# Will this change to a Trainium2 kernel pass its check?

The kernel runs 4 model parts in a row (aimv2, gmlpb, mamba370, rnnt) on the 8 cores of one Trainium2 chip. It is written with Tile and Bass and kept as a source tree under src/, which a build step joins into one file. The check builds it, runs it in the instruction-level simulator with the race detector on, and compares the outputs with a reference. The source before the change passes.

## The change

~~~diff
--- a/src/aimv2/attend.py
+++ b/src/aimv2/attend.py
@@ -6,11 +6,12 @@
         self.k, self.scores, self.banks, self.acc = k, scores, banks, acc
         self.freed, self.read, self.exp, self.slot, self.turn = {}, {}, {}, {}, 0
         self.acc_free = self.mix_free = 0
-    def weights(self, b, g):
+    def weights(self, b, g, between=lambda j: None):
         k, nc, (r0, cnt), (c0, n) = self.k, self.k.nc, GROUPS[g], BLOCKS[b]
         for j in range(cnt):
             k.act.hold(nc.tensor, self.freed.get(j, 0))
             nc.tensor.matmul(self.banks[j][:, 0:n], k["kT"][:, 128 * (r0 + j):128 * (r0 + j) + 128], k["qT"][:, c0:c0 + n], start=True, stop=False)
+            between(j)
         k.act.hold(nc.tensor, self.scores.row_count[b])
         for j in range(cnt):
             row = slice(32 * j, 32 * j + 1)
@@ -25,7 +26,7 @@
     def products(self, b, g, between):
         k, nc, (r0, cnt), nt = self.k, self.k.nc, GROUPS[g], BLOCKS[b][1] // 128
         if g == 0:
-            k.dve.hold(nc.tensor, self.acc_free)
+            k.act.hold(nc.tensor, self.acc_free)
         for r in range(r0, r0 + cnt):
             k.act.hold(nc.tensor, self.exp[b, r])
             s = self.slot[b, r]
@@ -39,15 +40,15 @@
         k.pe.hold(nc.vector, self.last_product)
         for h in range(nt // 2):
             k.dve(nc.vector.reciprocal(k["rinv"][:, 4 * b + 2 * h:4 * b + 2 * h + 2], self.acc[h][:].rearrange("p (t f) -> p t f", t=2)[:, :, 128]))
-        k.dve.hold(nc.vector)
-        k.pe.hold(nc.vector, self.mix_free)
+        k.dve.hold(nc.scalar)
+        k.pe.hold(nc.scalar, self.mix_free)
         for t in range(nt):
             out = self.acc[t // 2][:, 256 * (t % 2):256 * (t % 2) + 128]
-            last = nc.vector.tensor_scalar(k["mixn"][:, t, :], out, k["rinv"][:, 4 * b + t:4 * b + t + 1], None, ALU.mult)
-        self.acc_free = k.dve(last)
+            last = nc.scalar.activation(k["mixn"][:, t, :], out, ACT.Copy, scale=k["rinv"][:, 4 * b + t:4 * b + t + 1])
+        self.acc_free = k.act(last)
     def place(self, b):
         k, nc, nt = self.k, self.k.nc, BLOCKS[b][1] // 128
-        k.dve.hold(nc.tensor, self.acc_free)
+        k.act.hold(nc.tensor, self.acc_free)
         bank = self.scores.ring.take(nc.tensor)
         ps = bank[:].bitcast(BF16)
         for t in range(nt):
--- a/src/aimv2/attention.py
+++ b/src/aimv2/attention.py
@@ -8,7 +8,8 @@
 from src.common.dims import LN_EXP
 from src.common.feed import Feed, warm
 from src.common.flips import flip_out
-from src.common.section import finished, section
+from src.common.lanes import Ring
+from src.common.section import behind, finished, section
 from src.gmlpb.position import permute
 PIECES = (0, 0, 0, 3, 3, 3, 3, 3, 4, 4)
 def attention(k):
@@ -28,6 +29,7 @@
         view = gains(k, ga, k.bank[2])
         warm(k, k.bank[7], 8)
         feed, scaled = Feed(), {}
+        scores = Scores(k, k.bank[6:8], norm.copied)
         def between(i):
             if i == 0:
                 flip_out(k, k["ga"][:].unsqueeze(1), *view)
@@ -43,39 +45,46 @@
             if i == 7:
                 feed.add(project(k, 0, 1, norm, k.bank[2], scaled[0]), project(k, 1, 1, norm, k.bank[3], scaled[1]))
             feed.take(PIECES[i])
+            if i > 6:
+                scores.step()
         norm.run(between)
         own = own_rows(k, k.io[XT + 4])
         k.pool.hold(nc.gpsimd, k.pool(nc.gpsimd.memset(k["h0"][:], 0.0)))
         rows = vectors.load(k, k.io[XT + 5])
         k.stream.issue("up4")
         feed.add(project(k, 0, 2, norm, k.bank[2], scaled[0]), project(k, 1, 2, norm, k.bank[3], scaled[1]))
+        for n in (0, 0, 1, 0, 0, 1) + (0,) * 8:
+            feed.take()
+            if (1, 1) in norm.copied:
+                scores.step(n, 0)
         feed.drain()
-        k.act.hold(nc.tensor)
-        k.dve.hold(nc.tensor)
-        scores = Scores(k, k.bank[0:2])
         attend = Attend(k, scores, [k.bank[b] for b in (2, 3, 6, 7)], k.bank[4:6])
         feed.add(values(k, 1, norm, k.bank[5], scaled[2]), values(k, 2, norm, k.bank[4], scaled[2]))
         while feed.take():
-            scores.step(2, 0)
+            scores.step(1, 0)
         scores.step(12, 0)
         k.act.hold(nc.tensor)
+        k.dve.hold(nc.tensor)
+        scores.ring = Ring(k.bank[0:2])
         k.pe.hold(nc.gpsimd)
         permute(k)
         k.stream.issue("wzv")
         attend.weights(0, 0)
         for b in range(3):
-            for g in range(3):
-                if g < 2:
-                    attend.weights(b, g + 1)
-                elif b < 2:
-                    attend.weights(b + 1, 0)
-                if g == 0 and b:
-                    placed = attend.place(b - 1)
-                attend.products(b, g, lambda r: scores.step(1 + r % 2, b + 1))
+            attend.weights(b, 1, lambda j: scores.step(j % 2, b + 1))
+            if b:
+                placed = attend.place(b - 1)
+            attend.products(b, 0, lambda r: scores.step(1, b + 1))
+            attend.weights(b, 2, lambda j: scores.step(j % 2, b + 1))
+            attend.products(b, 1, lambda r: scores.step(2, b + 1))
+            attend.products(b, 2, lambda r: scores.step(1, b + 1))
+            if b < 2:
+                attend.weights(b + 1, 0)
             attend.normalize(b)
         end = attend.place(2)
         finished(k, "send1a", (k.dve, placed))
         finished(k, "send1b", (k.dve, end))
         finished(k, list(vectors.PLAN), (k.io[XT + 5], rows))
         finished(k, ["xo_0", "xo_1", "gm_0", "gm_1"], (k.io[XT + 4], own))
+        behind(k)
 
--- a/src/aimv2/dense.py
+++ b/src/aimv2/dense.py
@@ -8,7 +8,7 @@
 from src.gmlpb.loads import constants
 from src.gmlpb.position import Turn
 from src.mamba370 import weights
-ISSUE = {1: "down01", 2: "win1", 3: "win0", 5: "wout1", 6: "down11", 7: "down12"}
+ISSUE = {1: "down01", 2: "win1", 3: "win0", 5: "wout1"}
 def dense(k):
     nc = k.nc
     with section(k, "aimv2_dense"):
@@ -59,8 +59,7 @@
         dense_in.gelu_first(k, counts, banks)
         for _ in range(2):
             turned = turn.copy(nc.vector, k.dve)
-        k.stream.issue("mwo01")
-        last = warm(k, k.bank[4], 18)
+        last = warm(k, k.bank[4], 9)
         finished(k, ["wposT", "bank0", "bank1"], turned, (k.pe, last))
         finished(k, "bank2", (k.act, done[2]), (k.pe, last))
 
--- a/src/aimv2/norm.py
+++ b/src/aimv2/norm.py
@@ -1,37 +1,28 @@
-from src.aimv2.config import DIM, TILES
+from src.aimv2.config import TILES
 from src.aimv2.loads import x_tile
 from src.aimv2.plan import XN, XT
 from src.common.dims import ACT, ALU
 from src.common.flips import flip, flip_out
 from src.common.norms import rstd
-ON_DVE = (1, 3, 6, 9)
+ON_ACT = (4, 7)
 ROOTS = ((0, 1), (1, 3), (3, 5), (5, 7), (7, 9), (9, 10))
 class Norm:
     def __init__(self, k, banks):
         self.k, self.ready, self.freed, self.turned, self.banks = k, {}, {}, {}, banks
-        self.drained, self.square_count, self.root, self.copied, self.junk_free = {}, {}, {}, {}, {}
+        self.drained, self.root, self.copied, self.squared = {}, {}, {}, 0
     def load(self, i):
         if i >= XT:
             self.k.dve.hold(self.k.nc.sync, self.freed[i - XT])
         x_tile(self.k, i)
         self.ready[i] = self.k.io[i % XT].n
     def square(self, i):
-        k, nc, xt = self.k, self.k.nc, self.k[f"xt{i % XT}"]
-        junk, mean = k["junk0" if i in ON_DVE else "junk1"], k["stats1"][:, 0, i:i + 1]
-        if i in ON_DVE:
-            k.io[i % XT].hold(nc.vector, self.ready[i])
-            k.dve.hold(nc.vector, self.junk_free.get(k.dve, 0))
-            c = self.junk_free[k.dve] = k.dve(nc.vector.scalar_tensor_tensor(junk[:], xt[:], 1 / DIM, xt[:], ALU.mult, ALU.mult, accum_out=mean))
-            self.square_count[i] = (k.dve, c)
-        else:
-            k.io[i % XT].hold(nc.scalar, self.ready[i])
-            k.act.hold(nc.scalar, self.junk_free.get(k.act, 0))
-            c = self.junk_free[k.act] = k.act(nc.scalar.activation(junk[:], xt[:], ACT.Square, scale=1 / 32, accum_out=mean))
-            self.square_count[i] = (k.act, c)
+        k, nc, xt, st = self.k, self.k.nc, self.k[f"xt{i % XT}"], self.k["stats1"]
+        k.io[i % XT].hold(nc.scalar, self.ready[i])
+        k.act.hold(nc.scalar, self.squared)
+        self.squared = k.act(nc.scalar.activation(k["junk"][:], xt[:], ACT.Square, scale=1 / 32, accum_out=st[:, 0, i:i + 1]))
         for lo, hi in ROOTS:
             if i == hi - 1:
-                st, wait = k["stats1"], [self.square_count[t] for t in range(lo, hi)]
-                c = rstd(k, st[:, 1, lo:hi], st[:, 0, lo:hi], wait)
+                c = rstd(k, st[:, 1, lo:hi], st[:, 0, lo:hi], [(k.act, self.squared)])
                 self.root.update({t: c for t in range(lo, hi)})
     def scale(self, i):
         k, nc = self.k, self.k.nc
@@ -42,10 +33,19 @@
         self.freed[i] = k.dve(nc.vector.tensor_scalar(k[f"xn{i % XN}"][:], k[f"xt{i % XT}"][:], k["stats1"][:, 1, i:i + 1], None, ALU.mult))
     def turn(self, i):
         k = self.k
-        k.dve.hold(k.nc.tensor, max(self.freed[i], self.drained.get(i - 2, 0)))
+        k.dve.hold(k.nc.tensor, self.freed[i])
+        self.wait(k.nc.tensor, i - 2)
         self.view, self.turned[i] = flip(k, self.banks[i % 2], k[f"xn{i % XN}"], 128, 8)
     def drain(self, i):
-        self.drained[i] = flip_out(self.k, self.k["hT"][:, :, 128 * i:128 * i + 128], self.view, self.turned[i])
+        k, out = self.k, self.k["hT"][:, :, 128 * i:128 * i + 128]
+        if i in ON_ACT:
+            k.pe.hold(k.nc.scalar, self.turned[i])
+            self.drained[i] = (k.act, k.act(k.nc.scalar.copy(out, self.view)))
+        else:
+            self.drained[i] = (k.dve, flip_out(k, out, self.view, self.turned[i]))
+    def wait(self, engine, tile):
+        for lane in (self.k.dve, self.k.act):
+            lane.hold(engine, max((c for t, (at, c) in self.drained.items() if at is lane and t <= tile), default=0))
     def run(self, between):
         for i in range(3):
             self.square(i)
--- a/src/aimv2/plan.py
+++ b/src/aimv2/plan.py
@@ -1,5 +1,5 @@
 from src.aimv2.config import DIM, T
-from src.common.arena import EXTRA, RECV
+from src.common.arena import CONST, EXTRA, RECV
 from src.common.arena import WORK as W
 from src.common.dims import ABC, BF16, D, F32, OWN
 XT, XN, PT = 5, 4, 8
@@ -12,8 +12,7 @@
     "garows": (W + 34400, [8, 128], BF16),
     "ga": (W + 34400 + 256, [128, 8], F32),
     "stats1": (W + 34688, [128, 2, 16], F32),
-    "junk0": (W + 34816, [128, DIM], BF16),
-    "junk1": (W + 36864, [128, DIM], BF16),
+    "junk": (W + 34816, [128, DIM], BF16),
     **{f"xn{i}": (W + 38912 + 2048 * i, [128, DIM], BF16) for i in range(XN)},
     **{f"xt{i}": (W + 47104 + 2048 * i, [128, DIM], BF16) for i in range(XT)},
     **{f"pT{i}": (W + 38912 + 1024 * i, [128, 512], BF16) for i in range(PT)},
@@ -23,9 +22,9 @@
     "mixn": (W + 50176, [128, 4, 128], BF16),
     "send1a": (W + 57344, [128, 8, ABC], BF16),
     "send1b": (EXTRA + 6144, [128, 8, D], BF16),
-    "mx": (W + 53760, [128, 10, 4], F32),
-    "nm": (W + 53920, [128, 10], F32),
-    "rinv": (W + 53984, [128, 12], F32),
+    "mx": (CONST + 5216, [128, 10, 4], F32),
+    "nm": (CONST + 5376, [128, 10], F32),
+    "rinv": (CONST + 5440, [128, 12], F32),
     "recv1a": (RECV, [128, 8, ABC], BF16),
     "recv1b": (RECV + 1536, [128, 8, D], BF16),
     "x1_0": (W, [ABC, DIM], F32),
--- a/src/aimv2/qkv.py
+++ b/src/aimv2/qkv.py
@@ -16,18 +16,18 @@
     for kt in range(8):
         if kt == 0:
             scaled[0].hold(nc.tensor, scaled[1])
-            k.dve.hold(nc.tensor, norm.drained[tile])
-            k.act.hold(nc.tensor, norm.copied.get(i, 0))
+            norm.wait(nc.tensor, tile)
+            k.act.hold(nc.tensor, norm.copied.get((i, chunk - 1), 0))
         last = nc.tensor.matmul(bank[:, 0:n], k["wqkv"][:, kt, i, :], k["hT"][:, kt, c0:c0 + n], start=kt == 0, stop=kt == 7)
         if kt == 7:
             k.pe.hold(nc.scalar, k.pe(last))
-            norm.copied[i] = k.act(nc.scalar.copy(k["qk"[i] + "T"][:, c0:c0 + n], bank[:, 0:n]))
+            norm.copied[i, chunk] = k.act(nc.scalar.copy(k["qk"[i] + "T"][:, c0:c0 + n], bank[:, 0:n]))
         if kt % 2:
             yield
 def values(k, g, norm, bank, scaled):
     nc, (r0, cnt) = k.nc, VTILES[g]
     scaled[0].hold(nc.tensor, scaled[1])
-    k.dve.hold(nc.tensor, norm.drained[min(9, r0 + cnt - 1)])
+    norm.wait(nc.tensor, r0 + cnt - 1)
     for r in range(cnt):
         for kt in range(8):
             cols = slice(128 * (r0 + r), 128 * (r0 + r) + 128)
--- a/src/aimv2/scores.py
+++ b/src/aimv2/scores.py
@@ -2,9 +2,9 @@
 from src.common.dims import ALU, AX
 from src.common.lanes import Ring
 class Scores:
-    def __init__(self, k, banks):
-        self.k, self.ring, self.row_count, self.used = k, Ring(banks), {}, {}
-        self.todo = [(b, t, j) for b, (c0, n) in enumerate(BLOCKS) for t in range(c0 // 128, (c0 + n) // 128) for j in range(3)]
+    def __init__(self, k, banks, copied):
+        self.k, self.ring, self.copied, self.row_count, self.used = k, Ring(banks), copied, {}, {}
+        self.todo = [(b, t, j) for b, (c0, n) in enumerate(BLOCKS) for j in range(3) for t in range(c0 // 128, (c0 + n) // 128)]
     def step(self, count=1, block=None):
         k, nc = self.k, self.k.nc
         for _ in range(count):
@@ -12,6 +12,7 @@
                 return
             b, t, j = self.todo.pop(0)
             c0, n = BLOCKS[j]
+            k.act.hold(nc.tensor, max(self.copied[0, b], self.copied[1, j]))
             bank = self.ring.take(nc.tensor)
             k.pe.hold(nc.vector, k.pe(nc.tensor.matmul(bank[:, 0:n], k["qT"][:, 128 * t:128 * t + 128], k["kT"][:, c0:c0 + n], start=True, stop=True)))
             self.ring.give((k.dve, k.dve(nc.vector.tensor_reduce(k["mx"][:, t, j:j + 1], bank[:, 0:n], AX.X, ALU.max))))
--- a/src/common/consts.py
+++ b/src/common/consts.py
@@ -9,6 +9,7 @@
     "row": (CONST + 1920, [1, 512], BF16),
     "eps": (CONST + 2944, [128, 1], F32),
     "fold": (CONST + 2976, [128, 128], F32),
+    "scrap": (CONST + 5184, [128, 1], F32),
     "fold4": (CONST + 4672, [128, 128], F32),
 }
 def build(k):
--- a/src/common/kit.py
+++ b/src/common/kit.py
@@ -18,6 +18,7 @@
         self.bank = Banks(self)
         self.plan = {n: p for plan in plans for n, p in plan.items()}
         self.kept, self.used = {}, None
+        self.core = tc.nc.sync.partition_id()
         self.pe, self.act, self.dve, self.pool = self.engine_lanes = [Lane(tc, n) for n in ("pe", "act", "dve", "pool")]
         self.io = [Lane(tc, f"io{i}") for i in range(11)]
         self.lanes = [*self.engine_lanes, *self.io]
--- a/src/common/outputs.py
+++ b/src/common/outputs.py
@@ -1,7 +1,7 @@
 from src.common import exchange
 from src.common.dims import A, AB, ABC, BF16, CORES, D, SEQ
 def on_first(k):
-    return k.tc.If(k.nc.sync.partition_id() == 0)
+    return k.tc.If(k.core == 0)
 def gather(k, *sources):
     out = [k.nc.dram_tensor(name, [CORES, *t.shape], BF16) for name, t in sources]
     exchange.send(k, *[(g[:], t, "R p f -> S R p f") for g, (_, t) in zip(out, sources)])
--- a/src/common/section.py
+++ b/src/common/section.py
@@ -18,4 +18,11 @@
 def finished(k, names, *at):
     for n in [names] if isinstance(names, str) else names:
         k.early[n] = at
+def behind(k):
+    t = k["scrap"]
+    k.dve(k.nc.vector.memset(t[0:1, 0:1], 0.0))
+    k.act(k.nc.scalar.copy(t[32:33, 0:1], k["eps"][32:33, :]))
+    if k.pool.n:
+        k.pool.hold(k.nc.gpsimd)
+        k.pool(k.nc.gpsimd.memset(t[64:65, 0:1], 0.0))
 
--- a/src/gmlpb/dense_out.py
+++ b/src/gmlpb/dense_out.py
@@ -23,6 +23,6 @@
         finished(k, "y1", (dve, c))
         warm(k, k.bank[4], 8)
         finished(k, "send4", (dve, norm_in(k, c, k.bank[6])))
-        warm(k, k.bank[4], 18)
+        warm(k, k.bank[4], 12)
         tap_diagonals(k)
 
--- a/src/gmlpb/spatial.py
+++ b/src/gmlpb/spatial.py
@@ -1,6 +1,6 @@
 from src.common.dims import ABC
 from src.common.feed import warm
-from src.common.section import finished, section
+from src.common.section import behind, finished, section
 from src.gmlpb.config import TILE
 def spatial(k):
     nc, pe = k.nc, k.pe
@@ -21,5 +21,6 @@
         finished(k, "send3", copied[2], copied[3])
         for b in range(4):
             finished(k, f"bank{b}", (pe, pe.n), copied[b])
-        warm(k, k.bank[4], 12)
+        behind(k)
+        warm(k, k.bank[4], 10)
 
--- a/src/mamba370/loads.py
+++ b/src/mamba370/loads.py
@@ -1,8 +1,7 @@
 import concourse.bass as bass
 ALL = slice(None)
 def _zv(k):
-    pid = k.nc.sync.partition_id()
-    wu = k.ins["mamba370_w_u"][:, bass.ds(pid * 256, 256)]
+    wu = k.ins["mamba370_w_u"][:, bass.ds(k.core * 256, 256)]
     return [((ALL, 0), k.ins["mamba370_w_z"].rearrange("(k p) n -> p k n", p=128)), ((ALL, 1), wu.rearrange("(k p) n -> p k n", p=128))]
 def _pg(k):
     return [((ALL, ALL, slice(0, 256)), k.ins["mamba370_w_u"][:, 2048:2304].rearrange("(k p) n -> p k n", p=128)),
--- a/src/mamba370/project.py
+++ b/src/mamba370/project.py
@@ -47,9 +47,9 @@
         self.last[self.turned % 2] = n = k.dve(k.nc.vector.scalar_tensor_tensor(out, th[:], 1.0, bank[:], ALU.add, ALU.mult))
         self.turned += 1
         return n
-def steps(k, project, bank):
+def steps_in(k, project, bank):
     nc, act, dve, pe = k.nc, k.act, k.dve, k.pe
-    hf, xb, ab, dt, run = (k[n] for n in ("hf", "xb", "ab", "dt", "run"))
+    hf, xb, ab = (k[n] for n in ("hf", "xb", "ab"))
     pe.hold(nc.vector, project.dense(bank, DT, 4))
     c = dve(nc.vector.tensor_scalar(xb[:], bank[0:4, :], hf[:, 0:1], None, ALU.add))
     dve.hold(nc.scalar, c)
@@ -57,8 +57,11 @@
     act.hold(nc.scalar)
     act(nc.scalar.activation(ab[:], ab[:], ACT.Exp, scale=-1.0))
     act.hold(nc.scalar)
-    c = act(nc.scalar.activation(ab[:], ab[:], ACT.Ln, bias=1.0))
-    act.hold(nc.vector, c)
+    return act(nc.scalar.activation(ab[:], ab[:], ACT.Ln, bias=1.0))
+def steps_sum(k, ready):
+    nc, dve = k.nc, k.dve
+    hf, xb, ab, dt, run = (k[n] for n in ("hf", "xb", "ab", "dt", "run"))
+    k.act.hold(nc.vector, ready)
     dve(nc.vector.scalar_tensor_tensor(dt[:], xb[:], 0.0, ab[:], ALU.max, ALU.add))
     dve.hold(nc.vector)
     dve(nc.vector.tensor_scalar(xb[:], dt[:], hf[:, 1:2], -1.0, ALU.mult, ALU.mult))
--- a/src/mamba370/sequence.py
+++ b/src/mamba370/sequence.py
@@ -1,56 +1,65 @@
-from src.common.feed import warm
-from src.common.section import finished, section
+from src.aimv2.down import down_first
+from src.common.feed import Feed, warm
+from src.common.section import behind, finished, section
 from src.mamba370 import link
 from src.mamba370.mix import Mix
-from src.mamba370.project import Project, in_order, steps
+from src.mamba370.project import Project, in_order, steps_in, steps_sum
 EXP = "exp_and_others"
 def sequence(k):
     nc = k.nc
     with section(k, "mamba_sequence"):
         p = Project(k, k.bank[1:3], k.bank[3:5])
+        feed = Feed(down_first(k, 1, k.bank[0], 2))
         for lane, c in in_order(k):
             lane.hold(nc.tensor, c)
-        ran = steps(k, p, k.bank[0])
+        start = steps_in(k, p, k.bank[0])
         k.pe.hold(nc.sync)
         k.stream.issue("mwo10")
         nc.scalar.preload_act_table_set(EXP)
-        p.tile(2, nc.scalar, k.act)
+        p.tile(2, nc.vector, k.dve)
         p.tile(3, nc.vector, k.dve)
         p.tile(0, nc.scalar, k.act)
+        ran = steps_sum(k, start)
         p.conv(2)
         p.tile(1, nc.scalar, k.act)
         p.conv(3)
-        mix = Mix(k, k.bank[5:7], link.columns(k, ran, k.bank[0]))
+        mix = Mix(k, k.bank[5:7], link.columns(k, ran, k.bank[7]))
         mix.spread(0, ran)
+        p.conv(0)
         mix.fade(0)
-        p.conv(0)
-        got, copied = link.links(k, [(k.dve, max(p.u[3], mix.columns)), *p.evac.values()], [k.bank[1], k.bank[2], k.bank[0]])
+        mix.spread(1, ran)
         p.conv(1)
-        mix.spread(1, ran)
+        got, copied = link.links(k, [(k.dve, p.u[3]), *p.evac.values()], [k.bank[1], k.bank[2], k.bank[0]])
+        vd = link.values(k, p.u[1], k.bank[7])
         mix.fade(1)
-        vd = link.values(k, p.u[1], k.bank[7])
-        mix.join(0)
-        mix.acc = k.bank[3:5]
         k.dve.hold(nc.tensor, got)
         k.act.hold(nc.tensor, copied)
         p.gate(0, k.bank[1])
+        mix.join(0)
+        feed.take(3)
+        mix.acc = k.bank[3:5]
         k.dve.hold(nc.tensor, p.u[1])
         mix.product(0, vd)
         mix.spread(2, ran)
         mix.join(1)
+        mix.fade(2)
         p.gate(1, k.bank[2])
         k.stream.release("wf", k.pe, k.pe.n)
-        mix.fade(2)
+        feed.take(2)
         mix.product(1, vd)
         mix.spread(3, ran)
+        mix.join(2)
         first = mix.finish(0, nc.gpsimd, k.pool)
-        mix.join(2)
         mix.fade(3)
+        feed.take(2)
         mix.product(2, vd)
         mix.join(3)
+        feed.take(2)
         mix.product(3, vd)
         end = mix.finish(1, nc.vector, k.dve)
         finished(k, "send5", (k.dve, end), (k.pool, first))
+        behind(k)
         k.stream.issue("mwo11")
-        warm(k, k.bank[0], 14)
+        feed.drain()
+        warm(k, k.bank[1], 6)
 
--- a/src/rnnt/last.py
+++ b/src/rnnt/last.py
@@ -1,7 +1,7 @@
-from src.aimv2.down import down_first, down_rest
+from src.aimv2.down import down_rest
 from src.common.dims import LN_EXP, SIGMOID
 from src.common.feed import Feed
-from src.common.section import finished, section
+from src.common.section import behind, finished, section
 from src.mamba370 import own
 from src.rnnt.drive import drive
 from src.rnnt.loads import biases
@@ -20,18 +20,18 @@
         nc.scalar.preload_act_table_set(SIGMOID)
         first.drain()
         ready = k.dve.n
-        k.stream.issue("mwo11")
         k.io[2].hold(nc.tensor, rows)
         ready = drive(k, ready)
         k.io[2].hold(nc.vector, rows)
         k.pool.hold(nc.vector, padded)
         k.stream.issue("rup0")
         k.stream.issue("rdn0")
-        rest = Feed(own.w_out(k, 1, gained, lambda: None, k.bank[1]), down_first(k, 1, k.bank[7], 2), down_rest(k, k.bank[0]))
+        rest = Feed(own.w_out(k, 1, gained, lambda: None, k.bank[1]), down_rest(k, k.bank[0]))
         end = loop(k, ready, rest)
         rest.drain()
         k.stream.issue("rdn1")
         nc.scalar.preload_act_table_set(LN_EXP)
         end = mlp(k, end)
         finished(k, "y3", (k.dve, end))
+        behind(k)
 
--- a/src/rnnt/loop.py
+++ b/src/rnnt/loop.py
@@ -41,7 +41,7 @@
             act(nc.scalar.activation((rg if bank is a else zg)[:], bank[:, 128:256] if bank is a else bank[:, 0:128], ACT.Sigmoid))
         if i + 1 < STEPS:
             drive_part(k, i + 1)
-        feed.take(3)
+        feed.take(2)
         act.hold(nc.vector, act.n - 1)
         dve(nc.vector.tensor_tensor(rn[:], rg[:], a[:, 0:128], ALU.mult))
         dve.hold(nc.vector)
--- a/src/schedule.py
+++ b/src/schedule.py
@@ -39,12 +39,13 @@
     y1, = outputs.gather(k, ("y1_all", k["y1"][:]))
     sequence(k)
     exchange.send(k, (k["recv5"][:], k["send5"][:], "R p S f l -> S p R f l"))
+    first, = outputs.gather(k, ("y0_first", k["y0_0"][:]))
     last(k)
     outputs.store(k, outs[1], y1, ABC)
     y2, = outputs.gather(k, ("y2_all", k["y2"][:]))
+    rest, = outputs.gather(k, ("y0_rest", k["y0_1"][:]))
+    outputs.store(k, outs[0], first, ABC)
     outputs.store(k, outs[2], y2, AB)
-    first, rest = outputs.gather(k, ("y0_first", k["y0_0"][:]), ("y0_rest", k["y0_1"][:]))
-    outputs.store(k, outs[0], first, ABC)
     outputs.store_last(k, outs[0], rest)
     outputs.store_halves(k, outs[3], outputs.gather_halves(k, k["y3"]))
 
~~~

## Review

The change imports Ring from src/common/lanes.py. What do hold, give and take wait for in Lane and Ring?

~~~text
$ cat -n src/common/lanes.py | sed -n '1,31p'
1	class Lane:
2	    def __init__(self, tc, name):
3	        self.sem, self.n, self.seen = tc.alloc_semaphore(name), 0, {}
4	    def restart(self):
5	        self.n, self.seen = 0, {}
6	    def __call__(self, inst, by=1):
7	        inst.then_inc(self.sem, by)
8	        self.n += by
9	        return self.n
10	    def dma(self, inst):
11	        return self(inst, 16)
12	    def hold(self, engine, count=None):
13	        count = self.n if count is None else count
14	        if count > self.seen.get(engine.engine, 0):
15	            engine.wait_ge(self.sem, count)
16	            self.seen[engine.engine] = count
17	class Ring:
18	    def __init__(self, items):
19	        self.items, self.turn = list(items), -1
20	        self.credit = [None] * len(self.items)
21	    def restart(self):
22	        self.credit = [None] * len(self.items)
23	    def take(self, *engines):
24	        self.turn += 1
25	        credit = self.credit[self.turn % len(self.items)]
26	        for lane, count in credit or ():
27	            for engine in engines:
28	                lane.hold(engine, count)
29	        return self.items[self.turn % len(self.items)]
30	    def give(self, *credit, back=0):
31	        self.credit[(self.turn - back) % len(self.items)] = credit
~~~

The change places new tensors from CONST + 5184 on. Where do CONST, EXTRA, RECV and WORK appear in src/, and which tensors lie at neighbouring offsets?

~~~text
$ grep -rnE 'CONST|EXTRA|RECV|WORK' src
src/main.py:3:from src.common.consts import PLAN as CONSTS
src/main.py:24:    k = Kit(tc, ins, outs, [CONSTS, VECTORS, AIMV2, GMLPB, MAMBA, RNNT])
src/aimv2/plan.py:2:from src.common.arena import EXTRA, RECV
src/aimv2/plan.py:3:from src.common.arena import WORK as W
src/aimv2/plan.py:25:    "send1b": (EXTRA + 6144, [128, 8, D], BF16),
src/aimv2/plan.py:29:    "recv1a": (RECV, [128, 8, ABC], BF16),
src/aimv2/plan.py:30:    "recv1b": (RECV + 1536, [128, 8, D], BF16),
src/common/arena.py:5:CONST = 0
src/common/arena.py:6:RECV = 6 * KB
src/common/arena.py:7:WORK = 22 * KB
src/common/arena.py:11:EXTRA = RING + SLOT * SLOTS
src/common/consts.py:1:from src.common.arena import CONST
src/common/consts.py:4:    "ident": (CONST, [128, 128], BF16),
src/common/consts.py:5:    "ones": (CONST + 256, [128, 128], BF16),
src/common/consts.py:6:    "causal": (CONST + 512, [128, 128], BF16),
src/common/consts.py:7:    "identf": (CONST + 768, [128, 128], F32),
src/common/consts.py:8:    "sel": (CONST + 1280, [128, STEPS, 32], BF16),
src/common/consts.py:9:    "row": (CONST + 1920, [1, 512], BF16),
src/common/consts.py:10:    "eps": (CONST + 2944, [128, 1], F32),
src/common/consts.py:11:    "fold": (CONST + 2976, [128, 128], F32),
src/common/consts.py:12:    "fold4": (CONST + 4672, [128, 128], F32),
src/common/vectors.py:2:from src.common.arena import CONST
src/common/vectors.py:8:    "rows": (CONST + 3488, [ROWS, 128], BF16),
src/common/vectors.py:9:    "cols": (CONST + 3744, [128, ROWS], F32),
src/common/vectors.py:10:    "urows": (CONST + 4032, [16, 96], BF16),
src/common/vectors.py:11:    "ucols": (CONST + 4224, [96, 16], F32),
src/common/vectors.py:12:    "skip": (CONST + 4288, [128, 2], BF16),
src/common/vectors.py:13:    "hdt": (CONST + 4320, [4, 8], BF16),
src/common/vectors.py:14:    "hf": (CONST + 4352, [4, 8], F32),
src/common/vectors.py:15:    "h0": (CONST + 4384, [128, 128], BF16),
src/common/vectors.py:16:    "ghalf": (CONST + 4640, [128, 4], F32),
src/gmlpb/plan.py:1:from src.common.arena import EXTRA, RECV
src/gmlpb/plan.py:2:from src.common.arena import WORK as W
src/gmlpb/plan.py:5:WPP = [W + 12352, W + 13888, W + 16640, W + 18176, *(EXTRA + 1536 * i for i in range(4))]
src/gmlpb/plan.py:21:    "recv2": (RECV + 2560, [ABC, CORES, 192], BF16),
src/gmlpb/plan.py:22:    "recv3": (RECV + 5632, [ABC, CORES, 2, ABC], BF16),
src/mamba370/plan.py:1:from src.common.arena import EXTRA, RECV
src/mamba370/plan.py:2:from src.common.arena import WORK as W
src/mamba370/plan.py:11:    "recv4": (RECV + 8704, [128, CORES, 4, AB], BF16),
src/mamba370/plan.py:16:    "xb": (EXTRA, [4, T], F32),
(45 lines in all)
~~~

The first lines show that fold4 ends at 4672 + 512 = 5184, where scrap begins, and mx, nm and rinv end at 5440 + 48 = 5488, under RECV at 6144. Open: score readiness, Ring hand-over, attend's moved engine, mamba ordering. What does attention.py do in full?

~~~text
$ cat -n src/aimv2/attention.py | sed -n '1,80p'
1	from src.aimv2.attend import Attend
2	from src.aimv2.loads import own_rows, qkv_weight
3	from src.aimv2.norm import Norm
4	from src.aimv2.plan import XT
5	from src.aimv2.qkv import gains, project, scale_weight, values
6	from src.aimv2.scores import Scores
7	from src.common import vectors
8	from src.common.dims import LN_EXP
9	from src.common.feed import Feed, warm
10	from src.common.flips import flip_out
11	from src.common.section import finished, section
12	from src.gmlpb.position import permute
13	PIECES = (0, 0, 0, 3, 3, 3, 3, 3, 4, 4)
14	def attention(k):
15	    nc = k.nc
16	    with section(k, "aimv2_attention"):
17	        norm = Norm(k, k.bank[0:2])
18	        nc.scalar.preload_act_table_set(LN_EXP)
19	        norm.load(0)
20	        ga, w = k.io[XT], k.io[XT + 1:]
21	        ga.dma(nc.sync.dma_start(out=k["garows"][:], in_=k.ins["aimv2_g_a"].rearrange("(k p) -> k p", p=128)))
22	        norm.load(1)
23	        norm.load(2)
24	        norm.load(3)
25	        qkv_weight(k, 0, w[0])
26	        norm.load(4)
27	        qkv_weight(k, 1, w[1])
28	        view = gains(k, ga, k.bank[2])
29	        warm(k, k.bank[7], 8)
30	        feed, scaled = Feed(), {}
31	        def between(i):
32	            if i == 0:
33	                flip_out(k, k["ga"][:].unsqueeze(1), *view)
34	            if i == 1:
35	                scaled[0] = (k.dve, scale_weight(k, 0, w[0], nc.vector, k.dve))
36	            if i == 3:
37	                scaled[1] = (k.dve, scale_weight(k, 1, w[1], nc.vector, k.dve))
38	                qkv_weight(k, 2, w[2])
39	                scaled[2] = (k.pool, scale_weight(k, 2, w[2], nc.gpsimd, k.pool))
40	                feed.add(project(k, 0, 0, norm, k.bank[2], scaled[0]), project(k, 1, 0, norm, k.bank[3], scaled[1]))
41	            if i == 6:
42	                feed.add(values(k, 0, norm, k.bank[4], scaled[2]))
43	            if i == 7:
44	                feed.add(project(k, 0, 1, norm, k.bank[2], scaled[0]), project(k, 1, 1, norm, k.bank[3], scaled[1]))
45	            feed.take(PIECES[i])
46	        norm.run(between)
47	        own = own_rows(k, k.io[XT + 4])
48	        k.pool.hold(nc.gpsimd, k.pool(nc.gpsimd.memset(k["h0"][:], 0.0)))
49	        rows = vectors.load(k, k.io[XT + 5])
50	        k.stream.issue("up4")
51	        feed.add(project(k, 0, 2, norm, k.bank[2], scaled[0]), project(k, 1, 2, norm, k.bank[3], scaled[1]))
52	        feed.drain()
53	        k.act.hold(nc.tensor)
54	        k.dve.hold(nc.tensor)
55	        scores = Scores(k, k.bank[0:2])
56	        attend = Attend(k, scores, [k.bank[b] for b in (2, 3, 6, 7)], k.bank[4:6])
57	        feed.add(values(k, 1, norm, k.bank[5], scaled[2]), values(k, 2, norm, k.bank[4], scaled[2]))
58	        while feed.take():
59	            scores.step(2, 0)
60	        scores.step(12, 0)
61	        k.act.hold(nc.tensor)
62	        k.pe.hold(nc.gpsimd)
63	        permute(k)
64	        k.stream.issue("wzv")
65	        attend.weights(0, 0)
66	        for b in range(3):
67	            for g in range(3):
68	                if g < 2:
69	                    attend.weights(b, g + 1)
70	                elif b < 2:
71	                    attend.weights(b + 1, 0)
72	                if g == 0 and b:
73	                    placed = attend.place(b - 1)
74	                attend.products(b, g, lambda r: scores.step(1 + r % 2, b + 1))
75	            attend.normalize(b)
76	        end = attend.place(2)
77	        finished(k, "send1a", (k.dve, placed))
78	        finished(k, "send1b", (k.dve, end))
79	        finished(k, list(vectors.PLAN), (k.io[XT + 5], rows))
80	        finished(k, ["xo_0", "xo_1", "gm_0", "gm_1"], (k.io[XT + 4], own))
~~~

In attend.py, the multiplication into mixn in normalize moves to nc.scalar. Who waits for freed, read, slot, acc_free and mix_free there?

~~~text
$ cat -n src/aimv2/attend.py | sed -n '1,67p'
1	from src.aimv2.config import BLOCKS, CLASSES, GROUPS, SCALE
2	from src.aimv2.plan import PT
3	from src.common.dims import A, ACT, ALU, BF16, CORES, STEPS
4	class Attend:
5	    def __init__(self, k, scores, banks, acc):
6	        self.k, self.scores, self.banks, self.acc = k, scores, banks, acc
7	        self.freed, self.read, self.exp, self.slot, self.turn = {}, {}, {}, {}, 0
8	        self.acc_free = self.mix_free = 0
9	    def weights(self, b, g):
10	        k, nc, (r0, cnt), (c0, n) = self.k, self.k.nc, GROUPS[g], BLOCKS[b]
11	        for j in range(cnt):
12	            k.act.hold(nc.tensor, self.freed.get(j, 0))
13	            nc.tensor.matmul(self.banks[j][:, 0:n], k["kT"][:, 128 * (r0 + j):128 * (r0 + j) + 128], k["qT"][:, c0:c0 + n], start=True, stop=False)
14	        k.act.hold(nc.tensor, self.scores.row_count[b])
15	        for j in range(cnt):
16	            row = slice(32 * j, 32 * j + 1)
17	            last = nc.tensor.matmul(self.banks[j][:, 0:n], k["ones"][row, :], k[f"nmb{b % 2}"][row, 0:n], start=False, stop=True)
18	        self.scores.used[b] = c = k.pe(last)
19	        for j in range(cnt):
20	            s = self.turn % PT
21	            k.pe.hold(nc.scalar, max(c, self.read.get(s, 0)))
22	            self.freed[j] = self.exp[b, r0 + j] = k.act(nc.scalar.activation(k[f"pT{s}"][:, 0:n], self.banks[j][:, 0:n], ACT.Exp, scale=SCALE))
23	            self.slot[b, r0 + j] = s
24	            self.turn += 1
25	    def products(self, b, g, between):
26	        k, nc, (r0, cnt), nt = self.k, self.k.nc, GROUPS[g], BLOCKS[b][1] // 128
27	        if g == 0:
28	            k.dve.hold(nc.tensor, self.acc_free)
29	        for r in range(r0, r0 + cnt):
30	            k.act.hold(nc.tensor, self.exp[b, r])
31	            s = self.slot[b, r]
32	            for t in range(nt):
33	                out = self.acc[t // 2][:, 256 * (t % 2):256 * (t % 2) + 129]
34	                last = nc.tensor.matmul(out, k[f"pT{s}"][:, 128 * t:128 * t + 128], k["v"][:, r, 0:129], start=r == 0 and t % 2 == 0, stop=r == 9 and t % 2 == 1, skip_group_check=True)
35	            self.read[s] = self.last_product = k.pe(last)
36	            between(r)
37	    def normalize(self, b):
38	        k, nc, nt = self.k, self.k.nc, BLOCKS[b][1] // 128
39	        k.pe.hold(nc.vector, self.last_product)
40	        for h in range(nt // 2):
41	            k.dve(nc.vector.reciprocal(k["rinv"][:, 4 * b + 2 * h:4 * b + 2 * h + 2], self.acc[h][:].rearrange("p (t f) -> p t f", t=2)[:, :, 128]))
42	        k.dve.hold(nc.vector)
43	        k.pe.hold(nc.vector, self.mix_free)
44	        for t in range(nt):
45	            out = self.acc[t // 2][:, 256 * (t % 2):256 * (t % 2) + 128]
46	            last = nc.vector.tensor_scalar(k["mixn"][:, t, :], out, k["rinv"][:, 4 * b + t:4 * b + t + 1], None, ALU.mult)
47	        self.acc_free = k.dve(last)
48	    def place(self, b):
49	        k, nc, nt = self.k, self.k.nc, BLOCKS[b][1] // 128
50	        k.dve.hold(nc.tensor, self.acc_free)
51	        bank = self.scores.ring.take(nc.tensor)
52	        ps = bank[:].bitcast(BF16)
53	        for t in range(nt):
54	            last = nc.tensor.transpose(ps[:, 128 * t:128 * t + 128], k["mixn"][:, t, :], k["ident"][:])
55	        self.mix_free = k.pe(last)
56	        k.pe.hold(nc.vector, self.mix_free)
57	        for blk, lo, cols, name, core, cores, off, w in CLASSES:
58	            if blk == b:
59	                out, cells = k[name][:, core:core + cores, off:off + w], ps[:, lo:lo + cols]
60	                if w == A:
61	                    out, cells = out.rearrange("p c (i j) -> p c i j", i=STEPS), cells.rearrange("p (i c j) -> p c i j", i=STEPS, c=CORES)
62	                else:
63	                    cells = cells.rearrange("p (c l) -> p c l", l=w)
64	                last = nc.vector.tensor_copy(out, cells)
65	        c = k.dve(last)
66	        self.scores.ring.give((k.dve, c))
67	        return c
~~~

When is row_count set with the new order of todo, and what does the transposition of the maxima use?

~~~text
$ cat -n src/aimv2/scores.py | sed -n '1,37p'
1	from src.aimv2.config import BLOCKS
2	from src.common.dims import ALU, AX
3	from src.common.lanes import Ring
4	class Scores:
5	    def __init__(self, k, banks):
6	        self.k, self.ring, self.row_count, self.used = k, Ring(banks), {}, {}
7	        self.todo = [(b, t, j) for b, (c0, n) in enumerate(BLOCKS) for t in range(c0 // 128, (c0 + n) // 128) for j in range(3)]
8	    def step(self, count=1, block=None):
9	        k, nc = self.k, self.k.nc
10	        for _ in range(count):
11	            if not self.todo or block is not None and self.todo[0][0] > block:
12	                return
13	            b, t, j = self.todo.pop(0)
14	            c0, n = BLOCKS[j]
15	            bank = self.ring.take(nc.tensor)
16	            k.pe.hold(nc.vector, k.pe(nc.tensor.matmul(bank[:, 0:n], k["qT"][:, 128 * t:128 * t + 128], k["kT"][:, c0:c0 + n], start=True, stop=True)))
17	            self.ring.give((k.dve, k.dve(nc.vector.tensor_reduce(k["mx"][:, t, j:j + 1], bank[:, 0:n], AX.X, ALU.max))))
18	            if not self.todo or self.todo[0][0] > b:
19	                self.close(b)
20	    def close(self, b):
21	        k, nc, (c0, n) = self.k, self.k.nc, BLOCKS[b]
22	        t0, cnt = c0 // 128, n // 128
23	        k.dve.hold(nc.vector)
24	        k.dve(nc.vector.tensor_reduce(k["nm"][:, t0:t0 + cnt], k["mx"][:, t0:t0 + cnt, 0:3], AX.X, ALU.max, negate=True))
25	        k.dve.hold(nc.vector)
26	        if b:
27	            k.pe.hold(nc.vector, self.used["diag"])
28	        for t in range(cnt):
29	            last = nc.vector.tensor_scalar(k["diag"][:, t, :], k["ident"][:], k["nm"][:, t0 + t:t0 + t + 1], None, ALU.mult)
30	        k.dve.hold(nc.tensor, k.dve(last))
31	        bank = self.ring.take(nc.tensor)
32	        self.used["diag"] = k.pe(nc.tensor.matmul(bank[:, 0:n], k["ones"][:], k["diag"][:, 0:cnt, :], start=True, stop=True))
33	        k.pe.hold(nc.scalar, self.used["diag"])
34	        if b > 1:
35	            k.pe.hold(nc.scalar, self.used[b - 2])
36	        self.row_count[b] = k.act(nc.scalar.copy(k[f"nmb{b % 2}"][:, 0:n], bank[:, 0:n]))
37	        self.ring.give((k.act, self.row_count[b]))
~~~

Which yields, banks and waits do project and values have?

~~~text
$ cat -n src/aimv2/qkv.py | sed -n '1,38p'
1	from src.aimv2.config import CHUNKS, VTILES
2	from src.common.dims import ALU
3	from src.common.flips import flip
4	def gains(k, lane, bank):
5	    k.pool(k.nc.gpsimd.memset(k["v"][:, :, 128:129], 1.0))
6	    lane.hold(k.nc.tensor)
7	    return flip(k, bank, k["garows"], 8, 1)
8	def scale_weight(k, i, lane, engine, mine):
9	    lane.hold(engine)
10	    k.dve.hold(engine)
11	    for kt in range(8):
12	        last = engine.tensor_scalar(k["wqkv"][:, kt, i], k["wqkv"][:, kt, i], k["ga"][:, kt:kt + 1], None, ALU.mult)
13	    return mine(last)
14	def project(k, i, chunk, norm, bank, scaled):
15	    nc, (c0, n, tile) = k.nc, CHUNKS[chunk]
16	    for kt in range(8):
17	        if kt == 0:
18	            scaled[0].hold(nc.tensor, scaled[1])
19	            k.dve.hold(nc.tensor, norm.drained[tile])
20	            k.act.hold(nc.tensor, norm.copied.get(i, 0))
21	        last = nc.tensor.matmul(bank[:, 0:n], k["wqkv"][:, kt, i, :], k["hT"][:, kt, c0:c0 + n], start=kt == 0, stop=kt == 7)
22	        if kt == 7:
23	            k.pe.hold(nc.scalar, k.pe(last))
24	            norm.copied[i] = k.act(nc.scalar.copy(k["qk"[i] + "T"][:, c0:c0 + n], bank[:, 0:n]))
25	        if kt % 2:
26	            yield
27	def values(k, g, norm, bank, scaled):
28	    nc, (r0, cnt) = k.nc, VTILES[g]
29	    scaled[0].hold(nc.tensor, scaled[1])
30	    k.dve.hold(nc.tensor, norm.drained[min(9, r0 + cnt - 1)])
31	    for r in range(cnt):
32	        for kt in range(8):
33	            cols = slice(128 * (r0 + r), 128 * (r0 + r) + 128)
34	            last = nc.tensor.matmul(bank[:, 128 * r:128 * r + 128], k["hT"][:, kt, cols], k["wqkv"][:, kt, 2, :], start=kt == 0, stop=kt == 7)
35	        if r == cnt - 1:
36	            k.pe.hold(nc.scalar, k.pe(last))
37	            norm.copied["v"] = k.act(nc.scalar.copy(k["v"][:, r0:r0 + cnt, 0:128], bank[:, 0:128 * cnt].rearrange("p (r e) -> p r e", e=128)))
38	        yield
~~~

Bank 4 is covered by the wait on copied[0, 1]. Which constants does the configuration hold?

~~~text
$ grep -rnE '^(TILES|GROUPS|BLOCKS|CHUNKS|VTILES|CLASSES|SLOT|SLOTS|RING|LOADS|ORDER|KB|T|DIM|ACT|ABC|STEPS|EPS)\b|    \(\(|^    [a-z0-9_]*down|^    \("' src
src/aimv2/config.py:2:T, DIM, HID, HEADS = 1280, 1024, 2816, 8
src/aimv2/config.py:4:TILES = 10
src/aimv2/config.py:5:CHUNKS = [(0, 512, 3), (512, 512, 7), (1024, 256, 9)]
src/aimv2/config.py:6:BLOCKS = [(0, 512), (512, 512), (1024, 256)]
src/aimv2/config.py:7:VTILES = [(0, 4), (4, 4), (8, 2)]
src/aimv2/config.py:8:GROUPS = [(0, 4), (4, 4), (8, 2)]
src/aimv2/config.py:9:CLASSES = [(0, 0, 480, "send1a", 0, 8, 0, A), (0, 480, 32, "send1a", 0, 8, A, B), (1, 0, 256, "send1a", 0, 8, AB, C),
src/schedule.py:14:LOADS = [*gmlpb_loads.POSITION, *aimv2_loads.FIRST, *mamba_loads.W_IN, *aimv2_loads.DOWN[0], *gmlpb_loads.W_IN, *gmlpb_loads.W_OUT,
src/schedule.py:16:SLOT = [*range(14), 0,
src/common/arena.py:3:KB = 1024
src/common/arena.py:8:RING = 86 * KB
src/common/arena.py:9:SLOT = 8 * KB
src/common/arena.py:10:SLOTS = 14
src/common/dims.py:3:ACT, ALU, AX = mybir.ActivationFunctionType, mybir.AluOpType, mybir.AxisListType
src/common/dims.py:6:STEPS, SEQ = 10, 6
src/gmlpb/config.py:1:T, DIM, HALF, TILE, TILES = 768, 512, 1536, 96, 16
src/mamba370/config.py:1:T, DIM, INNER, HEADS, HEAD = 512, 1024, 2048, 4, 64
src/mamba370/loads.py:9:            ((ALL, ALL, slice(256, 260)), k.ins["mamba370_w_dt"].rearrange("(k p) n -> p k n", p=128))]
src/rnnt/config.py:1:DIM, GATES, MLP = 512, 1536, 2048
src/rnnt/config.py:2:EPS = 1e-5
~~~

sequence.py is the most reordered file. Which banks, waits and tensors are in use in the old order?

~~~text
$ cat -n src/mamba370/sequence.py | sed -n '1,55p'
1	from src.common.feed import warm
2	from src.common.section import finished, section
3	from src.mamba370 import link
4	from src.mamba370.mix import Mix
5	from src.mamba370.project import Project, in_order, steps
6	EXP = "exp_and_others"
7	def sequence(k):
8	    nc = k.nc
9	    with section(k, "mamba_sequence"):
10	        p = Project(k, k.bank[1:3], k.bank[3:5])
11	        for lane, c in in_order(k):
12	            lane.hold(nc.tensor, c)
13	        ran = steps(k, p, k.bank[0])
14	        k.pe.hold(nc.sync)
15	        k.stream.issue("mwo10")
16	        nc.scalar.preload_act_table_set(EXP)
17	        p.tile(2, nc.scalar, k.act)
18	        p.tile(3, nc.vector, k.dve)
19	        p.tile(0, nc.scalar, k.act)
20	        p.conv(2)
21	        p.tile(1, nc.scalar, k.act)
22	        p.conv(3)
23	        mix = Mix(k, k.bank[5:7], link.columns(k, ran, k.bank[0]))
24	        mix.spread(0, ran)
25	        mix.fade(0)
26	        p.conv(0)
27	        got, copied = link.links(k, [(k.dve, max(p.u[3], mix.columns)), *p.evac.values()], [k.bank[1], k.bank[2], k.bank[0]])
28	        p.conv(1)
29	        mix.spread(1, ran)
30	        mix.fade(1)
31	        vd = link.values(k, p.u[1], k.bank[7])
32	        mix.join(0)
33	        mix.acc = k.bank[3:5]
34	        k.dve.hold(nc.tensor, got)
35	        k.act.hold(nc.tensor, copied)
36	        p.gate(0, k.bank[1])
37	        k.dve.hold(nc.tensor, p.u[1])
38	        mix.product(0, vd)
39	        mix.spread(2, ran)
40	        mix.join(1)
41	        p.gate(1, k.bank[2])
42	        k.stream.release("wf", k.pe, k.pe.n)
43	        mix.fade(2)
44	        mix.product(1, vd)
45	        mix.spread(3, ran)
46	        first = mix.finish(0, nc.gpsimd, k.pool)
47	        mix.join(2)
48	        mix.fade(3)
49	        mix.product(2, vd)
50	        mix.join(3)
51	        mix.product(3, vd)
52	        end = mix.finish(1, nc.vector, k.dve)
53	        finished(k, "send5", (k.dve, end), (k.pool, first))
54	        k.stream.issue("mwo11")
55	        warm(k, k.bank[0], 14)
~~~

Which scratch tensors and banks do tile, conv, gate and steps share?

~~~text
$ cat -n src/mamba370/project.py | sed -n '1,66p'
1	from src.common.dims import A, AB, ACT, ALU, CORES, STEPS
2	from src.common.lanes import Ring
3	from src.mamba370.config import DT, T, VAL, Z
4	def in_order(k):
5	    nc, recv, hT = k.nc, k["recv4"], k["mhT"]
6	    k.pool(nc.gpsimd.memset(k["pre"][:, :, 0:4], 0.0))
7	    ready = []
8	    for t, (engine, lane) in enumerate(((nc.vector, k.dve), (nc.scalar, k.act), (nc.vector, k.dve), (nc.gpsimd, k.pool))):
9	        copy = engine.copy if engine is nc.scalar else engine.tensor_copy
10	        ready.append((lane, lane(copy(hT[:, t, 0:480].rearrange("p (i c j) -> p i c j", i=STEPS, c=CORES), recv[:, :, t, 0:A].rearrange("p c (i j) -> p i c j", i=STEPS)))))
11	    ready.append((k.dve, k.dve(nc.vector.tensor_copy(hT[:, :, 480:512].rearrange("p k (c j) -> p k c j", c=CORES), recv[:, :, :, A:AB].rearrange("p c k j -> p k c j")))))
12	    return ready
13	class Project:
14	    def __init__(self, k, banks, conv_banks):
15	        self.k, self.ring, self.conv_ring, self.evac, self.turned = k, Ring(banks), Ring(conv_banks), {}, 0
16	        self.u, self.last = {}, {}
17	    def dense(self, bank, lo, m):
18	        k = self.k
19	        for kt in range(4):
20	            last = k.nc.tensor.matmul(bank[0:m, :], k["wf"][:, kt, lo:lo + m], k["mhT"][:, kt, :], start=kt == 0, stop=kt == 3)
21	        return k.pe(last)
22	    def tile(self, f, engine, lane):
23	        k, bank = self.k, self.ring.take(self.k.nc.tensor)
24	        c = self.dense(bank, VAL + 128 * f, 128)
25	        k.pe.hold(engine, c)
26	        copy = engine.copy if engine is k.nc.scalar else engine.tensor_copy
27	        n = lane(copy(k["pre"][:, f, 4:516], bank[:]))
28	        self.ring.give((lane, n))
29	        self.evac[f] = (lane, n)
30	    def conv(self, f):
31	        k, nc, bank = self.k, self.k.nc, self.conv_ring.take(self.k.nc.tensor)
32	        lane, n = self.evac[f]
33	        lane.hold(nc.tensor, n)
34	        for j in range(4):
35	            last = nc.tensor.matmul(bank[:], k["dtap"][:, 4 * f + j, :], k["pre"][:, f, 1 + j:513 + j], start=j == 0, stop=j == 3)
36	        self.u[f] = self.silu(k["u"][:, f, :], bank, k.pe(last))
37	        self.conv_ring.give((k.dve, self.u[f]))
38	    def gate(self, f, bank):
39	        c = self.dense(bank, Z + 128 * f, 128)
40	        return self.silu(self.k["zs"][:, f, :], bank, c)
41	    def silu(self, out, bank, ready):
42	        k, th = self.k, self.k[f"th{self.turned % 2}"]
43	        k.pe.hold(k.nc.scalar, ready)
44	        k.dve.hold(k.nc.scalar, self.last.get(self.turned % 2, 0))
45	        c = k.act(k.nc.scalar.activation(th[:], bank[:], ACT.Tanh))
46	        k.act.hold(k.nc.vector, c)
47	        self.last[self.turned % 2] = n = k.dve(k.nc.vector.scalar_tensor_tensor(out, th[:], 1.0, bank[:], ALU.add, ALU.mult))
48	        self.turned += 1
49	        return n
50	def steps(k, project, bank):
51	    nc, act, dve, pe = k.nc, k.act, k.dve, k.pe
52	    hf, xb, ab, dt, run = (k[n] for n in ("hf", "xb", "ab", "dt", "run"))
53	    pe.hold(nc.vector, project.dense(bank, DT, 4))
54	    c = dve(nc.vector.tensor_scalar(xb[:], bank[0:4, :], hf[:, 0:1], None, ALU.add))
55	    dve.hold(nc.scalar, c)
56	    act(nc.scalar.activation(ab[:], xb[:], ACT.Abs))
57	    act.hold(nc.scalar)
58	    act(nc.scalar.activation(ab[:], ab[:], ACT.Exp, scale=-1.0))
59	    act.hold(nc.scalar)
60	    c = act(nc.scalar.activation(ab[:], ab[:], ACT.Ln, bias=1.0))
61	    act.hold(nc.vector, c)
62	    dve(nc.vector.scalar_tensor_tensor(dt[:], xb[:], 0.0, ab[:], ALU.max, ALU.add))
63	    dve.hold(nc.vector)
64	    dve(nc.vector.tensor_scalar(xb[:], dt[:], hf[:, 1:2], -1.0, ALU.mult, ALU.mult))
65	    dve.hold(nc.vector)
66	    return dve(nc.vector.tensor_tensor_scan(run[:], k["ones"][0:4, 0:1].to_broadcast([4, T]), xb[:], 0.0, ALU.mult, ALU.add))
~~~

Which waits does each of spread, fade and join have on the reordered calls?

~~~text
$ grep -rnE . src/mamba370/mix.py
1:from src.common.dims import A, AB, ACT, ALU, CORES, STEPS
2:from src.common.lanes import Ring
3:from src.mamba370.config import BEHIND, HEAD
4:class Mix:
5:    def __init__(self, k, banks, columns):
6:        self.k, self.ring, self.columns = k, Ring(banks), columns
7:        self.scaled, self.read, self.exp, self.joined = {}, {}, {}, {}
8:    def spread(self, h, ready):
9:        k, nc = self.k, self.k.nc
10:        bank = self.ring.take(nc.tensor)
11:        k.dve.hold(nc.tensor, ready)
12:        c = k.pe(nc.tensor.matmul(bank[:], k["identf"][0:4, h:h + 1].to_broadcast([4, 128]), k["run"][:], start=True, stop=True))
13:        self.scaled[h] = (bank, c)
14:    def fade(self, h):
15:        k, nc, rc, i = self.k, self.k.nc, self.k["runc"], h % 2
16:        bank, c = self.scaled[h]
17:        k.pe.hold(nc.vector, c)
18:        k.dve.hold(nc.vector, self.columns)
19:        k.dve.hold(nc.scalar, self.columns)
20:        if h:
21:            k.act.hold(nc.vector, self.exp[h - 1][0])
22:        for a in range(4):
23:            last = nc.vector.tensor_scalar(k["dg"][:, a, :], bank[:, 128 * a:128 * a + 128], rc[:, a, h:h + 1], 0.0, ALU.add, ALU.min)
24:        n = k.dve(last)
25:        k.pe.hold(nc.scalar, c)
26:        k.dve.hold(nc.scalar, max(n, self.joined.get(h - 2, 0)))
27:        diag = k.act(nc.scalar.activation(k[f"fdd{i}"][:], k["dg"][:], ACT.Exp))
28:        for a, (lo, cols) in enumerate(BEHIND):
29:            last = nc.scalar.activation(k[f"fdo{i}"][:, lo:lo + cols], bank[:, 128 * a + 128:512], ACT.Exp, bias=rc[:, a, h:h + 1])
30:        self.exp[h] = (diag, k.act(last))
31:        self.ring.give((k.act, self.exp[h][1]))
32:    def join(self, h):
33:        k, nc, i = self.k, self.k.nc, h % 2
34:        k.act.hold(nc.vector, self.exp[h][1])
35:        if h > 1:
36:            k.pe.hold(nc.vector, self.read[h - 2])
37:        k.dve(nc.vector.tensor_tensor(k[f"ltd{i}"][:], k[f"fdd{i}"][:], k["gtd"][:], ALU.mult))
38:        self.joined[h] = k.dve(nc.vector.tensor_tensor(k[f"lto{i}"][:], k[f"fdo{i}"][:], k["gto"][:], ALU.mult))
39:    def product(self, h, ready):
40:        k, nc, i = self.k, self.k.nc, h % 2
(59 lines in all)
~~~

What do columns, links and values read, write and wait for?

~~~text
$ cat -n src/mamba370/link.py | sed -n '1,42p'
1	from src.common.dims import ALU, BF16
2	from src.mamba370.config import BEHIND, T
3	def columns(k, ready, bank):
4	    nc, pe, dve = k.nc, k.pe, k.dve
5	    dve.hold(nc.tensor, ready)
6	    for r in range(4):
7	        for i, src in enumerate(("run", "dt")):
8	            last = nc.tensor.transpose(bank[:, 16 * i + 4 * r:16 * i + 4 * r + 4], k[src][:, 128 * r:128 * r + 128], k["identf"][0:4, 0:4])
9	    pe.hold(nc.vector, pe(last))
10	    dve(nc.vector.tensor_scalar(k["runc"][:], bank[:, 0:16].rearrange("p (r h) -> p r h", r=4), -1.0, None, ALU.mult))
11	    return dve(nc.vector.tensor_copy(k["dtc"][:], bank[:, 16:32].rearrange("p (r h) -> p r h", r=4)))
12	def values(k, ready, bank):
13	    nc, pe, dve = k.nc, k.pe, k.dve
14	    dve.hold(nc.tensor, ready)
15	    ps = bank[:].bitcast(BF16)
16	    for r in range(4):
17	        for f in range(2):
18	            last = nc.tensor.transpose(ps[:, 256 * r + 128 * f:256 * r + 128 * f + 128], k["u"][:, f, 128 * r:128 * r + 128], k["ident"][:])
19	    pe.hold(nc.vector, pe(last))
20	    dve.hold(nc.vector)
21	    dt = k["dtc"][:].rearrange("p r h -> p (r h)").unsqueeze(2).to_broadcast([128, 16, 64])
22	    return dve(nc.vector.tensor_tensor(k["vd"][:].rearrange("p r h e -> p (r h) e"), ps.rearrange("p (g e) -> p g e", e=64), dt, ALU.mult))
23	def links(k, ready, banks):
24	    nc, pe, dve, act = k.nc, k.pe, k.dve, k.act
25	    for lane, c in ready:
26	        lane.hold(nc.tensor, c)
27	    places = ((banks[0], 0), (banks[1], 0), (banks[2], 0), (banks[1], 384))
28	    counts = {}
29	    for a in (0, 2, 1, 3):
30	        bank, at = places[a]
31	        t0 = 128 * a
32	        counts[a] = pe(nc.tensor.matmul(bank[:, at:at + T - t0], k["u"][:, 2, t0:t0 + 128], k["u"][:, 3, t0:T], start=True, stop=True))
33	    for a in (0, 2, 1, 3):
34	        bank, at = places[a]
35	        pe.hold(nc.vector, counts[3] if a == 1 else counts[a])
36	        last = dve(nc.vector.tensor_tensor(k["gtd"][:, a, :], bank[:, at:at + 128], k["causal"][:], ALU.mult))
37	    dve.hold(nc.scalar, last)
38	    for a in range(3):
39	        bank, at = places[a]
40	        lo, n = BEHIND[a]
41	        copied = act(nc.scalar.copy(k["gto"][:, lo:lo + n], bank[:, at + 128:at + 128 + n]))
42	    return last, copied
~~~

Links leave bank 0 only after got and copied. What do down_first and down_rest read, write and finish, now that y0_0 is gathered before last?

~~~text
$ grep -rnE . src/aimv2/down.py
1:from src.common.dims import ABC, ALU, D
2:from src.common.section import finished
3:def down_first(k, n, bank, between=1):
4:    nc, pe, dve = k.nc, k.pe, k.dve
5:    for f in range(22):
6:        k.stream.ready(nc.tensor, f"down{n}{f // 8}")
7:        last = nc.tensor.matmul(bank[0:ABC, :], k["hid"][:, f, 0:ABC], k[f"down{n}{f // 8}"][:, f % 8, :], start=f == 0, stop=f == 21)
8:        if f == 21:
9:            c = pe(last)
10:            for j in range(3):
11:                k.stream.release(f"down{n}{j}", pe, c, last=False)
12:            pe.hold(nc.vector, c)
13:            cols = slice(512 * n, 512 * n + 512)
14:            c = dve(nc.vector.tensor_tensor(k["y0_0"][:, cols], bank[0:ABC, :], k["x1_0"][:, cols], ALU.add))
15:            finished(k, "y0_0", (dve, c))
16:        if f % between == between - 1:
17:            yield c if f == 21 else None
18:def down_rest(k, bank):
19:    nc, pe, dve = k.nc, k.pe, k.dve
20:    for f in range(22):
21:        for n in range(2):
22:            k.stream.ready(nc.tensor, f"down{n}{f // 8}")
23:            last = nc.tensor.matmul(bank[D * n:D * n + D, :], k["hid"][:, f, ABC:ABC + D], k[f"down{n}{f // 8}"][:, f % 8, :], start=f == 0, stop=f == 21)
24:        if f == 21:
25:            c = pe(last)
26:            for n in range(2):
27:                for j in range(3):
28:                    k.stream.release(f"down{n}{j}", pe, c)
29:            pe.hold(nc.vector, c)
30:            finished(k, "y0_1", (dve, dve(nc.vector.tensor_tensor(k["y0_1"][:], bank[:], k["x1_1"][:], ALU.add))))
31:        if f % 2:
32:            yield
~~~

down.py lines 5 to 17 show 11 yields for down_first with between 2 and an addition into y0_0 that ends on DVE. The lifetime of the register k.core and the Copy activation with a scale per row were not read in the library. Does the changed kernel pass the check?

## Verdict

1. The change starts the maxima during the norm, moves the normalization of mixn to ACT, reorders mamba_sequence and moves down_first(1) there.
2. Bytes: mx left xt3. scrap starts at 4672 + 512 = 5184, and rinv ends at 5440 + 48 = 5488, below RECV at 6144.
3. Counts: three steps in the norm, two in the loop, six with the values and the final step call close block 0. Each step waits for copied[0, b] and copied[1, j]. Chunk 0 has its 8 pieces by i = 5, chunk 1 by i = 9.
4. Banks: the full ACT and DVE holds on PE precede the new Ring on banks 0 and 1 and attend's reuse of 2 to 7. Bank 4 is covered by copied[0, 1], later than the first values copy.
5. Blocks 1 and 2 close before their weights: 12 and 6 steps are needed, and each b offers 17.
6. mixn and acc: ACT waits for DVE and mix_free; PE waits for the ACT count.
7. Mamba: conv(1) no longer covers gto, but gate(0) now precedes join(0), and its tanh wait on DVE lies behind the copies of links. Bank 0 is free after got and copied; bank 7 after u[1].
8. Open: the lifetime of k.core and the per-row scale of Copy; both are likely sound. The heaviest risk, gto, is closed.

Forecast: passes.

## The check

~~~text
tile_stack_aimv2_gmlpb_mamba370_rnnt.py: 50 modules, 1883 lines
Relative error of output 0 in the simulator: 3.386e-03
Relative error of output 1 in the simulator: 5.303e-03
Relative error of output 2 in the simulator: 7.127e-03
Relative error of output 3 in the simulator: 8.397e-03
1 passed
~~~

## What the pass rests on

The check passed, which leaves open what the safety rests on. In src/mamba370/mix.py, join(0) waits for exp[0], counted before links copies gto on ACT. With conv(1) ahead of links, does the place of gate(0) before join(0) alone order the read of gto?

The order gate(0) before join(0) in src/mamba370/sequence.py guards gto. ACT copies gto in link.links, while join(0) on DVE waits for exp[0], an earlier ACT count. The silu of gate(0) makes DVE wait for a tanh that ACT runs after those copies, so the later multiplication into lto0 is ordered. The old source had conv(1) between links and join(0) for this; the change moved it ahead of links. With join(0) first, DVE should read gto without any order against its ACT writes, and the race detector should stop the run.

~~~diff
--- a/src/mamba370/sequence.py
+++ b/src/mamba370/sequence.py
@@ -34,8 +34,8 @@
         mix.fade(1)
         k.dve.hold(nc.tensor, got)
         k.act.hold(nc.tensor, copied)
+        mix.join(0)
         p.gate(0, k.bank[1])
-        mix.join(0)
         feed.take(3)
         mix.acc = k.bank[3:5]
         k.dve.hold(nc.tensor, p.u[1])
~~~

Data race: the build should succeed and the race detector should report a RaceCondition on gto, between the DVE multiplication of join(0) in src/mamba370/mix.py and the ACT copy in src/mamba370/link.py.

~~~text
tile_stack_aimv2_gmlpb_mamba370_rnnt.py: 50 modules, 1883 lines
E   concourse.bass_interp.WorkerRaceCondition: Worker process crashed during simulation: 1 (exit code 1), 2 (exit code 1), 3 (exit code 1), 4 (exit code 1), 5 (exit code 1), 6 (exit code 1), 7 (exit code 1), 8 (exit code 1)
E   Worker 1 raised bass_rust.RaceCondition: Single-core race (core 0)
E   READ(timed_kernel/gto_2452) without proper synchronization with prior op WRITE(timed_kernel/gto_2452) which is Activation instruction #140, but this READ is only synchronized with Activation instructions through #139.
E   Prior Instruction I-2453 : ACT TensorCopy wait:S[dve]>=141 out=[dt.bfloat16@timed_kernel/gto_2452_set:[[768, 128], [1, 384]]] in=[dt.float32@bank1_set+128:[[512, 128], [1, 384]]]  update:S[act]++1 layer=timed_kernel
E   Current Instruction I-2485 : DVE TensorTensor out=[dt.bfloat16@timed_kernel/lto0_2484_set:[[768, 128], [1, 768]]] in=[dt.bfloat16@timed_kernel/fdo0_2424_set:[[768, 128], [1, 768]], dt.bfloat16@timed_kernel/gto_2452_set:[[768, 128], [1, 768]]] op=AluOpType.mult  update:S[dve]++1 layer=timed_kernel
E   Prior WRITE AP: PhysicalAccessPattern(ap=[[768, 128], [1, 384]], offset=0, dtype=dt.bfloat16, dynamic_ap_info=None, memref='timed_kernel/gto_2452', memsetref='timed_kernel/gto_2452_set', shape_register=None, bass_ap=None)
E   Current READ AP: PhysicalAccessPattern(ap=[[768, 128], [1, 768]], offset=0, dtype=dt.bfloat16, dynamic_ap_info=None, memref='timed_kernel/gto_2452', memsetref='timed_kernel/gto_2452_set', shape_register=None, bass_ap=None)
E   Shadow view of prior WRITE:1749
E   Shadow view of current READ:1782
E   Prior Instruction Traceback:
E     File "test_sim_stack_aimv2_gmlpb_mamba370_rnnt.py", line 1161, in test_tile_stack_aimv2_gmlpb_mamba370_rnnt
E       _rtest()
E     File "test_sim_stack_aimv2_gmlpb_mamba370_rnnt.py", line 867, in test_tile_stack_aimv2_gmlpb_mamba370_rnnt
E       _ret = tile_stack_aimv2_gmlpb_mamba370_rnnt_kernel(tc, ins, outs)
E     File "src/main.py:26, in tile_stack_aimv2_gmlpb_mamba370_rnnt_kernel
E       schedule__run(k)
E     File "src/schedule.py:40, in schedule__run
E       mamba370_sequence__sequence(k)
E     File "src/mamba370/sequence.py:32, in mamba370_sequence__sequence
E       got, copied = mamba370_link__links(k, [(k.dve, p.u[3]), *p.evac.values()], [k.bank[1], k.bank[2], k.bank[0]])
E     File "src/mamba370/link.py:41, in mamba370_link__links
E       copied = act(nc.scalar.copy(k["gto"][:, lo:lo + n], bank[:, at + 128:at + 128 + n]))
E   Current Instruction Traceback:
E     File "test_sim_stack_aimv2_gmlpb_mamba370_rnnt.py", line 1161, in test_tile_stack_aimv2_gmlpb_mamba370_rnnt
E       _rtest()
E     File "test_sim_stack_aimv2_gmlpb_mamba370_rnnt.py", line 867, in test_tile_stack_aimv2_gmlpb_mamba370_rnnt
E       _ret = tile_stack_aimv2_gmlpb_mamba370_rnnt_kernel(tc, ins, outs)
E     File "src/main.py:26, in tile_stack_aimv2_gmlpb_mamba370_rnnt_kernel
E       schedule__run(k)
E     File "src/schedule.py:40, in schedule__run
E       mamba370_sequence__sequence(k)
E     File "src/mamba370/sequence.py:37, in mamba370_sequence__sequence
E       mix.join(0)
E     File "src/mamba370/mix.py:38, in join
E       self.joined[h] = k.dve(nc.vector.tensor_tensor(k[f"lto{i}"][:], k[f"fdo{i}"][:], k["gto"][:], common_dims__ALU.mult))
E   caused by RuntimeError: in instruction I-2485: OpDebugInfo(OpDebugInfoData { op_name: None, tensorizer_id: None, filename: Some("tile_stack_aimv2_gmlpb_mamba370_rnnt.py"), lineno: Some(1308), bass_funcname: Some("mamba370_mix__Mix.join"), kernel_name: Some("test_tile_stack_aimv2_gmlpb_mamba370_rnnt:timed_kernel"), 
E   (The other workers' errors are in this exception's `raised`, and on stderr.)
1 failed
~~~

## Why

In src/mamba370/sequence.py the changed kernel runs conv(1) before link.links, whose ACT copies write gto. The hold of join(0) in src/mamba370/mix.py asks for exp[0], an act count older than those copies. What orders DVE's read of gto is gate(0), now ahead of join(0): its silu makes DVE wait for a tanh that ACT issues after the copies. With the two calls swapped, the race detector reported a RaceCondition on gto: the read was synchronized with ACT through #139, the write was #140. That isolates this order; the passing run does not isolate the change's other orders, counts and buffers.

In these runs, join(0) held where the silu of conv(1) or of gate(0) stood between link.links and join(0), and raced on gto where neither did.

Read before the verdict: src/common/lanes.py:1-31, src/aimv2/attention.py:1-80, src/aimv2/attend.py:1-67, src/aimv2/scores.py:1-37, src/aimv2/qkv.py:1-38, src/mamba370/sequence.py:1-55, src/mamba370/project.py:1-66, src/mamba370/link.py:1-42.
